# Will this change to a Trainium2 kernel pass its check?

The kernel runs 3 model parts in a row (wan, longf, mobilellm) on the 8 cores of one Trainium2 chip. It is written with Tile and Bass and kept as a source tree under src/, which a build step joins into one file. The check builds it, runs it in the instruction-level simulator with the race detector on, and compares the outputs with a reference. The source before the change passes.

## The change

~~~diff
--- a/src/schedule.py
+++ b/src/schedule.py
@@ -10,7 +10,7 @@
 from src.longf import weights as l_weights
 from src.mobilellm import attend as m_attend, down as m_down, enter as m_enter, output as m_output, plan as m_plan
 from src.mobilellm import up as m_up, weights as m_weights
-from src.wan import attention as w_attention, bias as w_bias, cross, cross_output, down, memkv, mod, norm, output, plan as w_plan, qkv, up
+from src.wan import attention as w_attention, bias as w_bias, cross, cross_output, down, memkv, mod, norm, plan as w_plan, qkv, up
 from src.wan import weights as w_weights
 from src.wan.tokens import own, rows_of
 FIRST, LAST = w_plan.STAGES[0], m_plan.STAGES[-1]
@@ -48,7 +48,6 @@
     mod.spread(kit)
     with section(kit, "cross gain") as s:
         w_bias.load_gain(kit, s)
-    output.run(kit)
     cross.run(kit)
     cross_output.run(kit)
     with section(kit, "longf loads") as s:
--- a/src/wan/bias.py
+++ b/src/wan/bias.py
@@ -14,12 +14,12 @@
         s.load("load_i", kit.sb[name], [(kit.sb[name][:], kit.ins[f"wan_{src}"][:].partition_broadcast(128))])
 def load_down(kit, s):
     s.load("load_f", kit.sb["b_down"], [(kit.sb["b_down"][:], kit.ins["wan_b_down"][:].partition_broadcast(128))])
-def bias_row(kit, psum, name, lo=0, n=384):
+def bias_row(kit, psum, name, lo=0, n=384, loose=False):
     if name in GROUPED:
         row, col = GROUPED[name]
         rhs = kit.sb["brow_g"][row:row + 1, col + lo:col + lo + n]
     else:
         row = 32 * WIDE.index(name)
         rhs = kit.sb["brow"][row:row + 1, lo:lo + n]
-    kit.nc.tensor.matmul(psum, lhsT=kit.sb["ones_sq"][row:row + 1, :], rhs=rhs, start=True, stop=False)
+    kit.nc.tensor.matmul(psum, lhsT=kit.sb["ones_sq"][row:row + 1, :], rhs=rhs, start=True, stop=False, skip_group_check=loose)
 
--- a/src/wan/cross.py
+++ b/src/wan/cross.py
@@ -1,8 +1,8 @@
 from src.common.base import ACT, ALU, AX
 from src.common.lines import section
 from src.common.warm import warm
-from src.wan.query import project
-from src.wan.wide import blocks
+from src.wan import config as C, output, query
+from src.wan.wide import Wide, blocks
 class Cross:
     def __init__(self, kit, s):
         self.kit, self.s, self.topped = kit, s, []
@@ -80,9 +80,10 @@
         self.s.finish(dve, sb[f"cmix{g}"])
 def run(kit):
     sb = kit.sb
-    with section(kit, "wan cross query and attention") as s:
-        x = Cross(kit, s)
-        project(kit, s, x)
+    with section(kit, "wan output and cross-attention") as s:
+        x, w = Cross(kit, s), query.sums(kit, s)
+        query.project(kit, s, x, w, output.run(kit, s, w))
+        co = sums(kit, s)
         warm(kit, s, 2, 14)
         x.exp(0, x.topped[0])
         ready = x.diagonals(0)
@@ -92,15 +93,29 @@
         x.exp(2, x.topped[2])
         ready = x.diagonals(1)
         x.values(0)
-        warm(kit, s, 7, 3)
         x.turn(1, ready)
+        s.pe.after(s.dve, x.mixed[0])
+        s.pe.after(s.act, x.exped[1])
+        for j in range(3):
+            co.step(0, j)
         ready = x.diagonals(2)
         x.values(1)
-        warm(kit, s, 7, 3)
+        s.pe.after(s.act, x.exped[2])
+        co.step(0, 3)
+        co.step(1, 0)
+        co.step(2, 0)
         x.turn(2, ready)
+        co.step(1, 1)
+        co.step(2, 1)
         x.values(2)
+        s.drop("w_co0", hold=True)
+        s.keep("w_co1")
         s.finish(s.dve, sb["stat"], sb["diag4"], sb["cq"])
         s.finish(s.act, sb["p2"], sb["p2_t"])
-        s.finish(s.pe, sb["memkv_all"], sb["p2"], sb["p2_t"], sb["heat"], *(sb[f"q2_t{c}"] for c in range(3)))
+        s.finish(s.pe, sb["memkv_all"], sb["p2"], sb["p2_t"], sb["heat"], *(sb[f"q2_t{c}"] for c in range(3)), *(sb[f"cmix{c}"] for c in range(3)), *kit.ps)
         s.finish(s.dve, sb["p2_t"], sb["ident"], *(sb[f"q2_t{c}"] for c in range(3)))
+BEGUN = (4, 2, 2)
+CO = (7, 0, 1)
+def sums(kit, s, opened=False):
+    return Wide(kit, s, "co", CO, list(range(C.KT)), lambda k: kit.sb[f"cmix{k // 4}"][:, k % 4, :], opened)
 
--- a/src/wan/cross_output.py
+++ b/src/wan/cross_output.py
@@ -3,38 +3,51 @@
 from src.common.lines import section
 from src.common.norms import moments, normalize, rsqrt, stats
 from src.common.warm import warm
-from src.wan import config as C
-from src.wan.wide import cut, wide
+from src.wan import config as C, cross
+from src.wan.wide import cut
 EMPTIER = ("act", "act", "act", "dve", "dve", "dve", "act", "dve", "act", "dve", "act", "dve")
+BANKS = (3, 4, 5, 2)
+PARTS = ((0, 0, 512), (1, 0, 512), (2, 0, 256), (2, 256, 512))
+def matmuls(kit, s):
+    w = cross.sums(kit, s, True)
+    for j in range(2, 6):
+        for c in range(3):
+            if j >= cross.BEGUN[c]:
+                w.step(c, j)
+    ends = [w.end(c, 6, lo, hi) for c, lo, hi in PARTS]
+    w.drop(True, 1)
+    return ends
 def run(kit):
     nc, sb = kit.nc, kit.sb
     with swap(kit, [(sb[f"h2_oth{c}"][:], sb[f"h2{c}"][:]) for c in range(3)]):
         with section(kit, "wan cross output") as s:
             pe, dve, act = s.pe, s.dve, s.act
-            s.claim(dve, sb["x2"], sb["x2_h"])
+            s.claim(dve, sb["x2"], sb["x2_h"], sb["stat"], *(sb[f"h2{c}"] for c in range(3)))
             s.claim(act, *(sb[f"h2{c}"] for c in range(3)))
-            ends = wide(kit, s, "co", list(range(C.KT)), lambda k: sb[f"cmix{k // 4}"][:, k % 4, :], hold=True, bias=False)
+            ends = matmuls(kit, s)
             warm(kit, s, 6, 8)
-            st, x2 = sb["stat"][:, 0:21], sb["x2"][:]
-            for c in range(3):
-                dve.after(pe, ends[c])
-                dve.did(nc.vector.tensor_tensor(out=sb["x2"][:, cut(c)], in0=kit.bank(c), in1=sb["x1"][:, cut(c)], op=ALU.add))
-                s.finish(dve, kit.ps[c // 2])
+            st, x2 = sb["stat"], sb["x2"][:]
+            for (c, lo, hi), end in zip(PARTS, ends):
+                cols = slice(512 * c + lo, 512 * c + hi)
+                dve.after(pe, end)
+                dve.did(nc.vector.tensor_tensor(out=sb["x2"][:, cols], in0=kit.bank(cross.CO[c])[:, lo:hi], in1=sb["x1"][:, cols], op=ALU.add))
+                s.touch(dve, cross.CO[c])
                 dve.after(dve)
-                stats(s, x2, st, c, 3)
-            moments(s, st, 3)
+                for i in range(cols.start // 256, cols.stop // 256):
+                    stats(s, x2, st, i, 6)
+            moments(s, st, 6)
             act.after(dve)
-            rsqrt(s, st[:, 20:21], st[:, 19:20], "eps6")
+            rsqrt(s, st[:, 38:39], st[:, 37:38], "eps6")
             dve.after(act)
-            ready = [normalize(s, sb["x2_h"][:, cut(c)], sb["x2"][:, cut(c)], st[:, 18:19], st[:, 20:21]) for c in range(3)]
+            ready = [normalize(s, sb["x2_h"][:, cut(c)], sb["x2"][:, cut(c)], st[:, 36:37], st[:, 38:39]) for c in range(3)]
+            emptied = {}
             for k in range(C.KT):
                 if k % 4 == 0:
                     pe.after(dve, ready[k // 4])
-                p = kit.bank16((3 + k) % 8)[:, 0:128]
-                if k >= 8:
-                    pe.after(*emptied[k - 8])
-                else:
-                    emptied = {} if k == 0 else emptied
+                bank = BANKS[k % 4]
+                p = kit.bank16(bank)[:, 0:128]
+                if k >= 4:
+                    pe.after(*emptied[k - 4])
                 line = getattr(s, EMPTIER[k])
                 line.after(pe, pe.did(nc.tensor.transpose(p, sb["x2_h"][:, k * 128:(k + 1) * 128], sb["ident"][:])))
                 scale, shift, out = sb["mod"][:, 48 + k:49 + k], sb["mod"][:, 36 + k:37 + k], sb[f"h2{k // 4}"][:, k % 4, :]
@@ -43,8 +56,9 @@
                 else:
                     n = dve.did(nc.vector.tensor_scalar(out=out, in0=p, scalar1=scale, scalar2=shift, op0=ALU.mult, op1=ALU.add))
                 emptied[k] = (line, n)
-                s.finish(line, sb[f"h2{k // 4}"], kit.ps[(3 + k) % 8 // 2])
+                s.touch(line, bank)
+                s.finish(line, sb[f"h2{k // 4}"])
             s.finish(dve, sb["x2"], sb["x1"], sb["x2_h"], sb["stat"], sb["mod"])
             s.finish(act, sb["eps6"])
-            s.finish(pe, *(sb[f"cmix{c}"] for c in range(3)), sb["x2_h"], sb["ident"], sb["heat"])
+            s.finish(pe, *(sb[f"cmix{c}"] for c in range(3)), sb["x2_h"], sb["ident"], sb["heat"], *kit.ps)
 
--- a/src/wan/output.py
+++ b/src/wan/output.py
@@ -1,33 +1,53 @@
 from src.common.base import ACT, ALU
-from src.common.lines import section
-from src.wan.wide import blocks, cut, turn, wide
+from src.wan import config as C
+from src.wan.wide import Wide, blocks, cut, turn
 ORDER = [3 * g + h for h in range(3) for g in range(4)]
+PARTS = ((0, 0, 512), (1, 0, 512), (2, 0, 256), (2, 256, 512))
 def block(kit, k):
     return kit.sb[f"mix_all{k % 3}"][:, 2 * (k // 3):2 * (k // 3) + 2, :]
-def run(kit):
-    nc, sb = kit.nc, kit.sb
-    with section(kit, "wan output") as s:
-        pe, dve, act = s.pe, s.dve, s.act
-        s.claim(dve, sb["x1"], sb["x1_b"])
-        s.claim(act, *(sb[f"x1_t{c}"] for c in range(3)))
-        ends = wide(kit, s, "o", ORDER, lambda k: block(kit, k), True, 4)
-        s.refill(pe, ends[0])
-        for c in range(3):
-            dve.after(pe, ends[c])
-            dve.did(nc.vector.tensor_tensor(out=sb["x1"][:, cut(c)], in0=kit.bank(c), in1=sb["gate2"][:, cut(c)], op=ALU.mult))
-            s.finish(dve, kit.ps[c // 2])
-            dve.after(dve)
-            ready = dve.did(nc.vector.tensor_tensor(out=sb["x1_b"][:, cut(c)], in0=sb["x1"][:, cut(c)], in1=sb["x_own"][:, cut(c)], op=ALU.add))
-            pe.after(dve, ready)
-            p = kit.bank16(3 + c)
-            act.after(pe, turn(kit, s, c, sb["x1_b"], p))
-            act.did(nc.scalar.activation(sb[f"x1_t{c}"][:], blocks(p), ACT.Copy))
-            s.finish(act, kit.ps[(3 + c) // 2], sb[f"x1_t{c}"])
-        for c in range(3):
-            dve.did(nc.vector.tensor_tensor(out=sb["x1"][:, cut(c)], in0=sb["x1"][:, cut(c)], in1=sb["x_own"][:, cut(c)], op=ALU.add))
+def run(kit, s, queries):
+    nc, sb, (pe, dve, act) = kit.nc, kit.sb, (s.pe, s.dve, s.act)
+    s.claim(dve, sb["x1"], sb["x1_b"], sb["q2"], *(sb[f"q2_t{c}"] for c in range(3)))
+    s.claim(act, *(sb[f"x1_t{c}"] for c in range(3)), sb["cq"], sb["p2"], sb["p2_t"])
+    w = Wide(kit, s, "o", (5, 6, 7), ORDER, lambda k: block(kit, k))
+    w.bias()
+    w.all(0, 8)
+    ends = [w.end(c, 8, lo, hi) for c, lo, hi in PARTS]
+    w.drop(hold=True)
+    s.refill(pe, ends[0])
+    ready = []
+    for (c, lo, hi), end in zip(PARTS, ends):
+        cols = slice(512 * c + lo, 512 * c + hi)
+        dve.after(pe, end)
+        dve.did(nc.vector.tensor_tensor(out=sb["x1"][:, cols], in0=kit.bank(5 + c)[:, lo:hi], in1=sb["gate2"][:, cols], op=ALU.mult))
+        s.touch(dve, 5 + c)
         dve.after(dve)
-        for c in range(3):
-            dve.did(nc.vector.tensor_tensor(out=sb["x1"][:, cut(c)], in0=sb["x1"][:, cut(c)], in1=sb["b_co"][:, cut(c)], op=ALU.add))
-        s.finish(dve, sb["x1"], sb["x_own"], sb["gate2"], sb["b_co"])
-        s.finish(pe, *(sb[f"mix_all{h}"] for h in range(3)), sb["brow"], sb["ones_sq"], sb["x1_b"], sb["ident"])
+        ready.append(dve.did(nc.vector.tensor_tensor(out=sb["x1_b"][:, cols], in0=sb["x1"][:, cols], in1=sb["x_own"][:, cols], op=ALU.add)))
+    turned = {}
+    def turned_part(c, k, count, part, last):
+        p = kit.bank16(3 + c % 2)
+        pe.after(dve, ready[part])
+        if c == 2 and k == 8:
+            pe.after(act, turned[0])
+        n = turn(kit, s, k, sb["x1_b"], p[:, 128 * (k % 4):], count)
+        if last:
+            act.after(pe, n)
+            turned[c] = act.did(nc.scalar.activation(sb[f"x1_t{c}"][:], blocks(p), ACT.Copy))
+            s.touch(act, 3 + c % 2)
+    turned_part(0, 0, 4, 0, True)
+    queries.bias()
+    turned_part(1, 4, 4, 1, True)
+    pe.after(act, turned[0])
+    queries.all(0, 2)
+    turned_part(2, 8, 2, 2, False)
+    turned_part(2, 10, 2, 3, True)
+    for c in range(3):
+        dve.did(nc.vector.tensor_tensor(out=sb["x1"][:, cut(c)], in0=sb["x1"][:, cut(c)], in1=sb["x_own"][:, cut(c)], op=ALU.add))
+    dve.after(dve)
+    for c in range(3):
+        dve.did(nc.vector.tensor_tensor(out=sb["x1"][:, cut(c)], in0=sb["x1"][:, cut(c)], in1=sb["b_co"][:, cut(c)], op=ALU.add))
+    s.finish(dve, sb["x1"], sb["x_own"], sb["gate2"], sb["b_co"])
+    s.finish(pe, *(sb[f"mix_all{h}"] for h in range(3)), sb["x1_b"])
+    s.finish(act, *(sb[f"x1_t{c}"] for c in range(3)))
+    return turned
 
--- a/src/wan/plan.py
+++ b/src/wan/plan.py
@@ -1,10 +1,10 @@
 from src.common.base import BF, F32
 from src.wan.config import D, G, H, HALF, HEADS, HT, KT, TILES
-STAGES = ["w_mod", "w_ln", "w_qkv", "w_attn", "w_mix", "w_o", "w_cq", "w_cross", "w_co", "w_up", "w_down", "w_out"]
+STAGES = ["w_mod", "w_ln", "w_q", "w_qkv", "w_attn", "w_mix", "w_o", "w_cq", "w_cross", "w_co", "w_up", "w_down", "w_out"]
 BUFFERS = [
     ("cond_row", [1, 384], BF, "w_mod", "w_mod"), ("cond", [128, 3], BF, "w_mod", "w_attn"),
     ("vec_rows", [93, 128], BF, "w_mod", "w_mod"), ("vecs", [128, 93], F32, "w_mod", "w_up"),
-    ("mod_a", [128, 12], F32, "w_mod", "w_mod"), ("mod_a_row", [12, 1, 128], F32, "w_mod", "w_ln"), ("mod_a_rows", [96, 1, 128], F32, "w_mod", "w_ln"),
+    ("mod_a", [128, 12], F32, "w_mod", "w_mod"), ("mod_a_row", [12, 1, 128], F32, "w_mod", "w_q"), ("mod_a_rows", [96, 1, 128], F32, "w_mod", "w_q"),
     ("mod_b", [128, 24], F32, "w_qkv", "w_qkv"), ("mod_b_row", [12, 2, 128], F32, "w_qkv", "w_attn"), ("mod_b_rows", [96, 2, 128], F32, "w_qkv", "w_attn"),
     ("gate_rows", [12, 2, 128], BF, "w_qkv", "w_attn"),
     ("mod", [128, 72], F32, "w_mod", "w_co"),
@@ -14,14 +14,14 @@
     ("brow", [128, D], BF, "w_attn", "w_cq"), ("brow_g", [128, 768], BF, "w_mod", "w_qkv"),
     ("g_q", [128, G], BF, "w_mod", "w_qkv"), ("g_k", [128, G], BF, "w_mod", "w_qkv"), ("g_ck", [128, G], BF, "w_mod", "w_qkv"),
     ("g_cq", [128, D], BF, "w_attn", "w_cq"),
-    *((f"x_half{j}", [128, 2, D], BF, "w_mod", "w_ln") for j in range(2)), ("ln_stat", [128, 84], F32, "w_ln", "w_ln"), *((f"h_t{b}", [128, KT, 256], BF, "w_ln", "w_qkv") for b in range(2)),
-    ("cos", [128, TILES, 64], BF, "w_mod", "w_ln"), ("sin", [128, TILES, 64], BF, "w_mod", "w_ln"),
-    ("cos2", [128, TILES, 64, 2], BF, "w_ln", "w_qkv"), ("sin2", [128, TILES, 64, 2], BF, "w_ln", "w_qkv"),
-    ("raw", [128, 2, G], BF, "w_qkv", "w_qkv"), ("rope_a", [128, 2, G], BF, "w_qkv", "w_qkv"), ("rope_b", [128, 2, G], BF, "w_qkv", "w_qkv"),
-    ("rot", [128, 2, TILES, G], BF, "w_qkv", "w_qkv"), ("square", [128, 512], BF, "w_qkv", "w_cq"),
-    ("ssq", [128, 9], F32, "w_qkv", "w_qkv"), ("sum_row", [9, 128], F32, "w_qkv", "w_qkv"), ("sum_rows", [72, 128], F32, "w_qkv", "w_qkv"),
-    ("rstd", [128, 9], F32, "w_qkv", "w_qkv"), ("stat", [128, 64], F32, "w_cross", "w_co"),
-    ("diag8", [128, 8, 128], BF, "w_qkv", "w_qkv"), ("diag4", [128, 4, 128], BF, "w_cross", "w_cross"), ("diag_m", [128, 128], BF, "w_qkv", "w_qkv"),
+    *((f"x_half{j}", [128, 2, D], BF, "w_mod", "w_q") for j in range(2)), ("ln_stat", [128, 84], F32, "w_ln", "w_ln"), *((f"h_t{b}", [128, KT, 256], BF, "w_q", "w_qkv") for b in range(2)),
+    ("cos", [128, TILES, 64], BF, "w_mod", "w_q"), ("sin", [128, TILES, 64], BF, "w_mod", "w_q"),
+    ("cos2", [128, TILES, 64, 2], BF, "w_q", "w_qkv"), ("sin2", [128, TILES, 64, 2], BF, "w_q", "w_qkv"),
+    ("raw", [128, 2, G], BF, "w_q", "w_qkv"), ("rope_a", [128, 2, G], BF, "w_q", "w_qkv"), ("rope_b", [128, 2, G], BF, "w_q", "w_qkv"),
+    ("rot", [128, 2, TILES, G], BF, "w_q", "w_qkv"), ("square", [128, 512], BF, "w_q", "w_cq"),
+    ("ssq", [128, 9], F32, "w_q", "w_qkv"), ("sum_row", [9, 128], F32, "w_qkv", "w_qkv"), ("sum_rows", [72, 128], F32, "w_qkv", "w_qkv"),
+    ("rstd", [128, 9], F32, "w_qkv", "w_qkv"), ("stat", [128, 64], F32, "w_o", "w_co"),
+    ("diag8", [128, 8, 128], BF, "w_qkv", "w_qkv"), ("diag4", [128, 4, 128], BF, "w_o", "w_cross"), ("diag_m", [128, 128], BF, "w_qkv", "w_qkv"),
     *((f"k_{o}{h}", [128, 512], BF, "w_qkv", "w_attn") for h in range(HEADS) for o in ("own", "oth")),
     ("v_own", [128, TILES, G], BF, "w_qkv", "w_attn"), ("v_oth", [128, TILES, G], BF, "w_qkv", "w_attn"),
     *((f"q_t{h}", [128, 512], BF, "w_qkv", "w_attn") for h in range(HEADS)),
@@ -30,9 +30,9 @@
     *((f"mix{h}", [128, 8, 64], BF, "w_attn", "w_mix") for h in range(3)), *((f"mix_all{h}", [128, 8, 64], BF, "w_attn", "w_o") for h in range(3)),
     ("x_own", [128, D], BF, "w_attn", "w_o"), ("gate2", [128, D], BF, "w_attn", "w_o"), ("gate5", [128, D], BF, "w_attn", "l_o"),
     ("x1", [128, D], F32, "w_o", "w_up"), ("b_co", [128, D], BF, "w_attn", "w_o"), ("b_down", [128, D], BF, "w_up", "w_up"), ("x1_b", [128, D], BF, "w_o", "w_o"), *((f"x1_t{c}", [128, 4, 128], BF, "w_o", "w_cq") for c in range(3)),
-    ("q2", [128, D], BF, "w_cq", "w_cq"), *((f"q2_t{c}", [128, 4, 128], BF, "w_cq", "w_cross") for c in range(3)), ("cq", [128, 4], F32, "w_cq", "w_cross"),
-    ("p2", [128, H, 256], BF, "w_cross", "w_cross"), ("p2_t", [128, 2 * H, 128], BF, "w_cross", "w_cross"),
-    *((f"cmix{c}", [128, 4, 128], BF, "w_cross", "w_co") for c in range(3)), ("x2", [128, D], F32, "w_co", "l_o"),
+    ("q2", [128, D], BF, "w_o", "w_cq"), *((f"q2_t{c}", [128, 4, 128], BF, "w_o", "w_cross") for c in range(3)), ("cq", [128, 4], F32, "w_o", "w_cross"),
+    ("p2", [128, H, 256], BF, "w_o", "w_cross"), ("p2_t", [128, 2 * H, 128], BF, "w_o", "w_cross"),
+    *((f"cmix{c}", [128, 4, 128], BF, "w_o", "w_co") for c in range(3)), ("x2", [128, D], F32, "w_co", "l_o"),
     ("x2_h", [128, D], BF, "w_co", "w_co"), *((f"h2{o}{c}", [128, 4, 128], BF, "w_co", "w_up") for c in range(3) for o in ("", "_oth")),
     ("hid", [128, HT, 256], BF, "w_up", "l_o"), ("x2g", [128, 384], F32, "w_down", "l_o"),
     *((f"part{i}{o}", [128, HALF], BF, "w_down", "l_o") for i in range(2) for o in ("", "_oth")),
--- a/src/wan/query.py
+++ b/src/wan/query.py
@@ -1,39 +1,52 @@
 from src.common.base import ACT, ALU, AX
 from src.common.norms import rsqrt
 from src.wan import config as C
-from src.wan.wide import blocks, cut, turn, wide
-def project(kit, s, cross):
+from src.wan.wide import Wide, blocks, cut, turn
+TAIL = 6
+def sums(kit, s):
+    return Wide(kit, s, "cq", (0, 1, 2), list(range(C.KT)), lambda k: kit.sb[f"x1_t{k // 4}"][:, k % 4, :])
+def project(kit, s, cross, w, turned):
     nc, sb = kit.nc, kit.sb
     pe, dve, act = s.pe, s.dve, s.act
     total = sb["cq"][:, 3:4]
-    ends = wide(kit, s, "cq", list(range(C.KT)), lambda k: sb[f"x1_t{k // 4}"][:, k % 4, :])
-    ready, squared, turned = [], [], []
+    w.all(2, 4)
+    pe.after(act, turned[1])
+    w.all(4, C.KT - TAIL)
+    pe.after(act, turned[2])
+    ends = [w.end(c, C.KT - TAIL) for c in range(3)]
+    w.drop()
+    ready, squared, topped = [], [], []
     for c in range(3):
         dve.after(pe, ends[c])
         ready.append(dve.did(nc.vector.tensor_tensor(out=sb["q2"][:, cut(c)], in0=kit.bank(c), in1=sb["g_cq"][:, cut(c)], op=ALU.mult)))
         act.after(dve, ready[c])
         act.after(act)
         squared.append(act.did(nc.scalar.activation(sb["square"][:, 0:512], kit.bank(c), ACT.Square, accum_out=sb["cq"][:, c:c + 1])))
+    turns, scored = [], {}
     for c, bank in enumerate((3, 0, 1)):
         pe.after(dve, ready[c])
         if c:
             pe.after(act, squared[bank])
-        turned.append(turn(kit, s, c, sb["q2"], kit.bank16(bank)))
-    for c, bank in enumerate((3, 0, 1)):
-        dve.after(pe, turned[c])
+        turns.append(turn(kit, s, 4 * c, sb["q2"], kit.bank16(bank)))
+    def scores(c, bank):
+        dve.after(pe, turns[c])
         pe.after(dve, dve.did(nc.vector.tensor_copy(sb[f"q2_t{c}"][:], blocks(kit.bank16(bank)))))
         if c == 2:
             pe.after(act, squared[1])
-        turned.append(cross.scores(c))
-        if c == 1:
-            dve.after(act, squared[2])
-            act.after(dve, dve.did(nc.vector.tensor_reduce(out=total, in_=sb["cq"][:, 0:3], axis=AX.X, op=ALU.add)))
-            scaled = rsqrt(s, total, total, "eps6", 1.0 / C.D)
-    for c in range(3):
-        cross.top(c, turned[3 + c])
-        if c == 0:
-            dve.after(act, scaled)
-            dve.did(nc.vector.tensor_scalar(out=total, in0=total, scalar1=C.SCALE, scalar2=None, op0=ALU.mult))
+        scored[c] = cross.scores(c)
+    scores(0, 3)
+    scores(1, 0)
+    dve.after(act, squared[2])
+    act.after(dve, dve.did(nc.vector.tensor_reduce(out=total, in_=sb["cq"][:, 0:3], axis=AX.X, op=ALU.add)))
+    scaled = rsqrt(s, total, total, "eps6", 1.0 / C.D)
+    cross.top(0, scored[0])
+    dve.after(act, scaled)
+    dve.did(nc.vector.tensor_scalar(out=total, in0=total, scalar1=C.SCALE, scalar2=None, op0=ALU.mult))
+    dve.after(dve)
+    cross.topped.append(cross.scale(0))
+    scores(2, 1)
+    for c in range(1, 3):
+        cross.top(c, scored[c])
         dve.after(dve)
         cross.topped.append(cross.scale(c))
     s.finish(dve, sb["g_cq"])
--- a/src/wan/wide.py
+++ b/src/wan/wide.py
@@ -1,34 +1,31 @@
 from src.wan import config as C
 from src.wan.bias import bias_row
-def wide(kit, s, name, order, lhs, hold=False, tail=6, bias=True):
-    nc, views = kit.nc, {}
-    def weights(j):
-        if j // 2 not in views:
-            views[j // 2] = s.weights(f"w_{name}{j // 2}")
-        return views[j // 2]
-    def step(j, c):
-        w = weights(j)[:, j % 2, c * 512:(c + 1) * 512]
-        return nc.tensor.matmul(kit.bank(c), lhsT=lhs(order[j]), rhs=w, start=j == 0 and not bias, stop=j == C.KT - 1)
-    for c in range(3 * bias):
-        bias_row(kit, kit.bank(c), f"b_{name}", c * 512, 512)
-    for j in range(C.KT - tail):
+class Wide:
+    def __init__(self, kit, s, name, banks, order, lhs, opened=False):
+        self.kit, self.s, self.name, self.banks, self.order, self.lhs, self.opened, self.views = kit, s, name, banks, order, lhs, opened, {}
+    def bias(self):
         for c in range(3):
-            last = step(j, c)
-        if j % 2:
-            s.pe.did(last)
-            s.drop(f"w_{name}{j // 2}", hold=hold)
-    ends = []
-    for c in range(3):
-        for j in range(C.KT - tail, C.KT):
-            last = step(j, c)
-        ends.append(s.pe.did(last))
-    for i in range((C.KT - tail) // 2, C.KT // 2):
-        s.drop(f"w_{name}{i}", hold=hold)
-    return ends
-def turn(kit, s, c, src, psum):
-    for j in range(4):
-        k = 4 * c + j
-        last = kit.nc.tensor.transpose(psum[:, j * 128:(j + 1) * 128], src[:, k * 128:(k + 1) * 128], kit.sb["ident"][:])
+            bias_row(self.kit, self.kit.bank(self.banks[c]), f"b_{self.name}", c * 512, 512, True)
+        self.opened = True
+    def step(self, c, j, lo=0, hi=512):
+        if j // 2 not in self.views:
+            self.views[j // 2] = self.s.weights(f"w_{self.name}{j // 2}")
+        w = self.views[j // 2][:, j % 2, c * 512 + lo:c * 512 + hi]
+        return self.kit.nc.tensor.matmul(self.kit.bank(self.banks[c])[:, lo:hi], lhsT=self.lhs(self.order[j]), rhs=w, start=j == 0 and not self.opened, stop=j == C.KT - 1, skip_group_check=True)
+    def all(self, lo, hi):
+        for j in range(lo, hi):
+            for c in range(3):
+                self.step(c, j)
+    def end(self, c, first, lo=0, hi=512):
+        for j in range(first, C.KT):
+            last = self.step(c, j, lo, hi)
+        return self.s.pe.did(last)
+    def drop(self, hold=False, first=0):
+        for i in range(first, C.KT // 2):
+            self.s.drop(f"w_{self.name}{i}", hold=hold)
+def turn(kit, s, k, src, psum, count=4):
+    for j in range(count):
+        last = kit.nc.tensor.transpose(psum[:, j * 128:(j + 1) * 128], src[:, (k + j) * 128:(k + j + 1) * 128], kit.sb["ident"][:])
     return s.pe.did(last)
 def cut(c, n=512):
     return slice(c * n, (c + 1) * n)
~~~

## Review

The change merges the attention output, cross query, cross attention and the start of the cross output sums into one section and shifts plan stages. How do claim, finish, touch, drop, keep, weights, refill and did work in src/common/lines.py?

~~~text
$ cat -n src/common/lines.py | sed -n '1,80p'
1	from contextlib import contextmanager
2	class Line:
3	    def __init__(self, engine, sem):
4	        self.engine, self.sem, self.n = engine, sem, 0
5	    def did(self, inst, by=1):
6	        inst.then_inc(self.sem, by)
7	        self.n += by
8	        return self.n
9	    def after(self, line, n=None):
10	        self.engine.wait_ge(line.sem, line.n if n is None else n)
11	class Section:
12	    def __init__(self, kit):
13	        nc, sem = kit.nc, kit.sems
14	        self.kit, self.done, self.loaded, self.read, self.groups, self.touched, self.recent = kit, {}, {}, {}, {}, {}, []
15	        self.pe, self.dve, self.act = Line(nc.tensor, sem["pe"]), Line(nc.vector, sem["dve"]), Line(nc.scalar, sem["act"])
16	        self.pool, self.sp = Line(nc.gpsimd, sem["pool"]), Line(nc.sync, sem["sp"])
17	    def finish(self, line, *tensors, n=None):
18	        self.done.setdefault((line.sem, line.n if n is None else n), []).extend(t[:] for t in tensors)
19	    def claim(self, line, *tensors):
20	        line.engine.clobber_nop([line.engine.lower_ap(t[:]) for t in tensors])
21	    def touch(self, line, *banks):
22	        for bank in banks:
23	            self.touched[line.sem, bank // 2] = line.n
24	    def load(self, group, tensor, parts, engine=None, reads=()):
25	        engine = engine or self.kit.nc.sync
26	        sem = self.kit.sems[group]
27	        entry = self.groups.setdefault(group, [sem, 0, []])
28	        for dst, src in parts:
29	            engine.dma_start(out=dst, in_=src).then_inc(sem, 16)
30	            entry[1] += 16
31	        entry[2] += [tensor, *reads]
32	    def weights(self, name, line=None):
33	        stream = self.kit.stream
34	        slot = stream.slot(name)
35	        if slot in self.loaded:
36	            (line or self.pe).engine.wait_ge(stream.sems[slot], self.loaded[slot])
37	        return stream.get(name)
38	    def drop(self, name, line=None, n=None, hold=False):
39	        stream, line = self.kit.stream, line or self.pe
40	        self.read[stream.slot(name)] = (line, line.n if n is None else n)
41	        stream.release(name)
42	        if not hold:
43	            self.refill()
44	    def release(self, name):
45	        self.kit.stream.release(name)
46	    def refill(self, line=None, n=None, upto=None, pace=None):
47	        stream = self.kit.stream
48	        if line:
49	            self.sp.after(line, n)
50	        while (slot := stream.free(upto)) is not None:
51	            if slot in self.read:
52	                self.sp.after(*self.read[slot])
53	            if pace and len(self.recent) >= pace:
54	                self.sp.engine.wait_ge(*self.recent[-pace])
55	            self.loaded[slot] = stream.issue(self.loaded.get(slot, 0))
56	            self.recent.append((stream.sems[slot], self.loaded[slot]))
57	    def prefetch(self, count):
58	        stream = self.kit.stream
59	        for _ in range(count):
60	            slot = stream.free(None)
61	            self.loaded[slot] = stream.issue()
62	    def keep(self, *names, line=None):
63	        stream, line = self.kit.stream, line or self.pe
64	        for name in names:
65	            self.read[stream.slot(name)] = (line, line.n)
66	    def close(self):
67	        stream = self.kit.stream
68	        for slot, (line, n) in self.read.items():
69	            if slot not in self.loaded:
70	                self.finish(line, stream.slots[slot], n=n)
71	        for (sem, pair), n in self.touched.items():
72	            self.done.setdefault((sem, n), []).append(self.kit.ps[pair][:])
73	        for line in (self.pe, self.dve, self.act, self.pool, self.sp):
74	            if line.n:
75	                self.done.setdefault((line.sem, line.n), [])
76	        for sem, n, tensors in self.groups.values():
77	            self.done.setdefault((sem, n), []).extend(t[:] for t in tensors)
78	        for slot, n in self.loaded.items():
79	            self.done.setdefault((stream.sems[slot], n), []).append(stream.slots[slot][:])
80	@contextmanager
~~~

Section.close in src/common/lines.py lists what each semaphore count guards, and touch keeps one count per semaphore and bank pair. How does section() open and end a critical section?

~~~text
$ cat -n src/common/lines.py | sed -n '78,85p'
78	        for slot, n in self.loaded.items():
79	            self.done.setdefault((stream.sems[slot], n), []).append(stream.slots[slot][:])
80	@contextmanager
81	def section(kit, name):
82	    s = Section(kit)
83	    with kit.tc.tile_critical(name=name, done=s.done):
84	        yield s
85	        s.close()
~~~

The diff shows part of src/wan/cross.py only. What do diagonals, values, turn, scores, top, exp and scale read, write, wait for and put in which PSUM banks?

~~~text
$ cat -n src/wan/cross.py | sed -n '1,80p'
1	from src.common.base import ACT, ALU, AX
2	from src.common.lines import section
3	from src.common.warm import warm
4	from src.wan.query import project
5	from src.wan.wide import blocks
6	class Cross:
7	    def __init__(self, kit, s):
8	        self.kit, self.s, self.topped = kit, s, []
9	        self.exped, self.emptied, self.mixed, self.turned = {}, {}, {}, {}
10	    def pair(self, g):
11	        return self.kit.pair((2, 3, 0)[g])
12	    def scores(self, g):
13	        pe, sb, p = self.s.pe, self.kit.sb, self.pair(g)
14	        for j in range(4):
15	            h = 4 * g + j
16	            keys = sb["memkv_all"][:, 2 * (h // 3):2 * (h // 3) + 2, h % 3, :]
17	            last = pe.engine.matmul(p[:, j * 256:(j + 1) * 256], lhsT=sb[f"q2_t{g}"][:, j, :], rhs=keys, start=True, stop=True)
18	        return pe.did(last)
19	    def top(self, g, scored):
20	        dve, st = self.s.dve, self.kit.sb["stat"]
21	        top = st[:, 4 * g:4 * g + 4]
22	        dve.after(self.s.pe, scored)
23	        dve.did(dve.engine.tensor_reduce(out=top, in_=self.pair(g).rearrange("p (a b) -> p a b", a=4), axis=AX.X, op=ALU.max, negate=True))
24	        self.s.touch(dve, (4, 6, 0)[g])
25	    def scale(self, g):
26	        top = self.kit.sb["stat"][:, 4 * g:4 * g + 4]
27	        return self.s.dve.did(self.s.dve.engine.tensor_scalar(out=top, in0=top, scalar1=self.kit.sb["cq"][:, 3:4], scalar2=None, op0=ALU.mult))
28	    def exp(self, g, topped):
29	        act, sb = self.s.act, self.kit.sb
30	        st, p = sb["stat"], self.pair(g)
31	        act.after(self.s.dve, topped)
32	        for j in range(4):
33	            h = 4 * g + j
34	            self.exped[g] = act.did(act.engine.activation(
35	                sb["p2"][:, h, :], p[:, j * 256:(j + 1) * 256], ACT.Exp, scale=sb["cq"][:, 3:4], bias=st[:, h:h + 1], accum_out=st[:, 12 + h:13 + h]))
36	        self.s.touch(act, (4, 6, 0)[g])
37	    def diagonals(self, g):
38	        dve, sb = self.s.dve, self.kit.sb
39	        inverse = sb["stat"][:, 24 + 4 * g:28 + 4 * g]
40	        dve.after(self.s.act, self.exped[g])
41	        dve.did(dve.engine.reciprocal(out=inverse, in_=sb["stat"][:, 12 + 4 * g:16 + 4 * g]))
42	        dve.after(dve)
43	        if g >= 1:
44	            dve.after(self.s.pe, self.turned[g - 1])
45	        for j in range(4):
46	            n = dve.did(dve.engine.tensor_scalar(out=sb["diag4"][:, j, :], in0=sb["ident"][:], scalar1=inverse[:, j:j + 1], scalar2=None, op0=ALU.mult))
47	        return n
48	    def turn(self, g, ready):
49	        pe, act, dve, sb = self.s.pe, self.s.act, self.s.dve, self.kit.sb
50	        pe.after(dve, ready)
51	        if g >= 1:
52	            pe.after(act, self.emptied[g - 1][0])
53	            pe.after(dve, self.emptied[g - 1][1])
54	        t, out = self.kit.pair(1), sb["p2_t"][:, 8 * g:8 * g + 8, :]
55	        for b in range(8):
56	            last = pe.engine.matmul(t[:, b * 128:(b + 1) * 128], lhsT=sb["p2"][:, 4 * g + b // 2, b % 2 * 128:b % 2 * 128 + 128], rhs=sb["diag4"][:, b // 2, :], start=True, stop=True)
57	            if b == 3:
58	                first = pe.did(last)
59	        self.turned[g] = pe.did(last)
60	        act.after(pe, first)
61	        a = act.did(act.engine.activation(out[:, 0:4, :], blocks(t[:, 0:512]), ACT.Copy))
62	        dve.after(pe, self.turned[g])
63	        self.s.touch(act, 2)
64	        self.emptied[g] = (a, dve.did(dve.engine.tensor_copy(out[:, 4:8, :], blocks(t[:, 512:1024]))))
65	        self.s.touch(dve, 2)
66	    def values(self, g):
67	        pe, dve, sb = self.s.pe, self.s.dve, self.kit.sb
68	        o = self.kit.bank((4, 6, 5)[g])
69	        pe.after(self.s.act, self.exped[min(g, 1)])
70	        pe.after(self.s.act, self.emptied[g][0])
71	        for j in range(4):
72	            h = 4 * g + j
73	            if j == 2:
74	                pe.after(dve, self.emptied[g][1])
75	            for t in range(2):
76	                last = pe.engine.matmul(o[:, j * 128:(j + 1) * 128], lhsT=sb["memkv_all"][:, 2 * (h // 3) + t, 3 + h % 3, :], rhs=sb["p2_t"][:, 2 * h + t, :], start=t == 0, stop=t == 1)
77	        dve.after(pe, pe.did(last))
78	        self.mixed[g] = dve.did(dve.engine.tensor_copy(sb[f"cmix{g}"][:], blocks(o)))
79	        self.s.touch(dve, (4, 6, 5)[g])
80	        self.s.finish(dve, sb[f"cmix{g}"])
~~~

values() puts cmix sums in banks 4, 6, 5 and scores() uses pairs 2, 3, 0. Open hazards: bank 7 or 1 read while its other half is summed, co sums in banks 7, 0, 1 against exp. The sections use kit.bank, kit.bank16, kit.pair and kit.ps. How does src/common/base.py map these to the PSUM tensors?

~~~text
$ cat -n src/common/base.py | sed -n '1,30p'
1	from concourse import bass, mybir
2	BF, F32, U8 = mybir.dt.bfloat16, mybir.dt.float32, mybir.dt.uint8
3	ALU, ACT, AX = mybir.AluOpType, mybir.ActivationFunctionType, mybir.AxisListType
4	PE, DVE, SCALAR, POOL, SP = (
5	    mybir.EngineType.PE, mybir.EngineType.DVE, mybir.EngineType.Activation, mybir.EngineType.Pool, mybir.EngineType.SP,
6	)
7	CORES = 8
8	GROUPS = [list(range(CORES))]
9	EXP_SET, RSQRT_SET = "natural_log_exp_and_others", "abs_reciprocal_sqrt_and_small"
10	HEADS_FROM = 2
11	SIZE = {BF: 2, F32: 4, U8: 1}
12	def nbytes(shape, dtype):
13	    n = SIZE[dtype]
14	    for d in shape[1:]:
15	        n *= d
16	    return n
17	class Kit:
18	    def __init__(self, tc, ins, outs):
19	        self.tc, self.nc, self.ins, self.outs = tc, tc.nc, ins, outs
20	        self.sb, self.stream, self.turn, self.collected = None, None, 0, 0
21	    def bank(self, b):
22	        return self.ps[b // 2][:, (b % 2) * 512:(b % 2) * 512 + 512]
23	    def pair(self, p):
24	        return self.ps[p][:, :]
25	    def bank16(self, b):
26	        return self.bank(b).bitcast(BF)
27	def head_group(pid):
28	    return (pid + 6 - HEADS_FROM) % 6
29	def ds(start, size):
30	    return bass.ds(start, size)
~~~

Left open: the claims of the merged section, which omit stat, diag4 and cmix. What do the pages say of tile_critical, clobber_nop and skip_group_check?

~~~text
$ grep -rnE 'tile_critical|clobber_nop|skip_group_check' docs
(library or docs, not printed)
~~~

The search pointed to docs/trainium-docs/programming-models/02-tile.md, lines 118 to 180, for sections with done lists and clobber_nop. Which engine waits at the entry of such a section, per instruction or per engine, and what does an unlisted tensor get?

~~~text
$ cat -n docs/trainium-docs/programming-models/02-tile.md | sed -n '114,184p'
(library or docs, not printed)
~~~

The earlier search pointed to docs/trainium-docs/memories/02-psum.md, lines 156 to 169 and 226, on start bits and the group lint. Do start=False matmuls on half of a bank, and a DVE read of the other half, obey the rules there?

~~~text
$ cat -n docs/trainium-docs/memories/02-psum.md | sed -n '128,186p'
(library or docs, not printed)
~~~

Line 169 of 02-psum.md says that in the simulator's group check a matmul with skip_group_check=True opens no group. Line 183 of 02-psum.md heads a section on bank collisions: does a DVE read of half a bank collide with PE writes to the other half?

~~~text
$ cat -n docs/trainium-docs/memories/02-psum.md | sed -n '183,232p'
(library or docs, not printed)
~~~

Line 206 of 02-psum.md rules that unordered accesses of two engines to one bank and quadrant raise PsumBankConflict whatever their bytes; in the diff, DVE reads columns 0 to 255 of bank 7 after ends[2], before PE's part for columns 256 to 511 is awaited. Which library lines state how the conflict is decided?

~~~text
$ grep -rnE 'PsumBankConflict|psum_bank_conflict|bank_conflict|PSUM_COLLISION' lib/concourse
(library or docs, not printed)
~~~

The library grep pointed to lib/concourse/race_detector.pyi line 44. What does the stub say of when PsumBankConflict is raised, and is it of a class that the detector can leave out?

~~~text
$ cat -n lib/concourse/race_detector.pyi | sed -n '1,80p'
(library or docs, not printed)
~~~

The stub confirms that any unordered pair of two engines on one bank and quadrant conflicts, reads included. Does the check report the unordered accesses of PE and DVE to the bank that is summed in halves?

## Verdict

1. The change merges output, cross query and cross attention and starts the co sums early. It cuts the tail of the third 512-column sum in two: PARTS has (2, 0, 256) and (2, 256, 512), both in bank 7 in output.py and bank 1 in cross_output.py.
2. Before, the third sum had one end and DVE waited for ends[2], so PE had finished the bank. Now PE issues the second half right after ends[2] without waiting for DVE, and DVE reads columns 0 to 255 after ends[2] alone. Nothing orders that read against the second half's writes to columns 256 to 511. 02-psum.md line 206 and race_detector.pyi lines 44 to 49 make this PsumBankConflict, whatever the bytes. It fires.
3. Early co sums: bank 7 waits for exped[1], banks 0 and 1 for exped[2], cmix0 for mixed[0] (cross.py diff, scores and exp lines 12 to 36). Closed.
4. Query sums: banks 4 to 7 are read before scores through ready and turned; bank 2 is covered because DVE waits for squared[2] before the q2_t2 copy that scores(2) awaits. Closed.
5. Ring: w_co0 is dropped and w_co1 kept at the count of values(2), behind their matmuls (lines.py 38 to 65). Closed.
6. Half-bank bits: bias or j 0 starts the whole bank, and the lint is off. Closed.

Forecast: data race.

## The check

~~~text
tile_stack_wan_longf_mobilellm.py: 49 modules, 2632 lines
E   concourse.bass_interp.WorkerRaceCondition: Worker process crashed during simulation: 1 (exit code 1), 2 (exit code 1), 3 (exit code 1), 4 (exit code 1), 5 (exit code 1), 6 (exit code 1), 7 (exit code 1), 8 (exit code 1)
E   Worker 1 raised bass_rust.PsumBankConflict: PSUM bank conflict (core 0): DVE READ(ps3) and the earlier PE WRITE(ps3) both use PSUM bank 7, partitions 0-31, and nothing orders them: the earlier instruction is PE instruction #679 and engine DVE is only synchronized with PE instructions through #675. Two engines may not access one 2048-byte PSUM bank within the same 32-partition quadrant at the same time, reads included and whether or not their bytes overlap (here partitions 0-127 on PE and 0-127 on DVE): the bank is one single-ported RAM per partition and the hardware does not arbitrate. On trn2 the NEFF runs to completion and NRT reports TRAINIUM_NC_ERROR_TYPE_PSUM_COLLISION (NRT_EXEC_COMPLETED_WITH_ERR, code 1004), a colliding read can return corrupted data and a colliding Activation or DVE write is mostly dropped; measured for every pairing of a PE write, an Activation read or write and a DVE read or write in one block, clean across quadrants and across banks. Order the two with a semaphore wait, or put them on different banks. (neuron-cc's scheduler fences such pairs, in a pass
E   Prior Instruction I-2339 :  PE Matmult out=[dt.float32@ps3_set+768:[[1024, 128], [1, 256]]] in=[dt.bfloat16@timed_kernel/ring0_94_set+2816:[[3072, 128], [1, 256]], dt.bfloat16@timed_kernel/mix_all2_136_set+384:[[512, 128], [1, 128]]] start_tensor_calc=False stop_tensor_calc=True tile_size=(128, 128) tile_position=(0, 0)  update:S[pe]++1 layer=timed_kernel
E   Current Instruction I-2370 : DVE TensorTensor wait:S[pe]>=114 out=[dt.float32@timed_kernel/x1_153_set+1024:[[1536, 128], [1, 256]]] in=[dt.float32@ps3_set+512:[[1024, 128], [1, 256]], dt.bfloat16@timed_kernel/gate2_176_set+1024:[[1536, 128], [1, 256]]] op=AluOpType.mult  update:S[dve]++1 layer=timed_kernel
E   Prior WRITE AP: PhysicalAccessPattern(ap=[[1024, 128], [1, 256]], offset=768, dtype=dt.float32, dynamic_ap_info=None, memref='ps3', memsetref='ps3_set', shape_register=None, bass_ap=None)
E   Current READ AP: PhysicalAccessPattern(ap=[[1024, 128], [1, 256]], offset=512, dtype=dt.float32, dynamic_ap_info=None, memref='ps3', memsetref='ps3_set', shape_register=None, bass_ap=None)
E   Prior Instruction Traceback:
E     File "test_sim_stack_wan_longf_mobilellm.py", line 1161, in test_tile_stack_wan_longf_mobilellm
E       _rtest()
E     File "test_sim_stack_wan_longf_mobilellm.py", line 867, in test_tile_stack_wan_longf_mobilellm
E       _ret = tile_stack_wan_longf_mobilellm_kernel(tc, ins, outs)
E     File "src/main.py:7, in tile_stack_wan_longf_mobilellm_kernel
E       schedule__run(tc, ins, outs)
E     File "src/schedule.py:102, in schedule__run
E       schedule__wan_layer(kit, y0)
E     File "src/schedule.py:51, in schedule__wan_layer
E       wan_cross__run(kit)
E     File "src/wan/cross.py:85, in wan_cross__run
E       wan_query__project(kit, s, x, w, wan_output__run(kit, s, w))
E     File "src/wan/output.py:15, in wan_output__run
E       ends = [w.end(c, 8, lo, hi) for c, lo, hi in wan_output__PARTS]
E     File "src/wan/wide.py:21, in end
E       last = self.step(c, j, lo, hi)
E     File "src/wan/wide.py:14, in step
E       return self.kit.nc.tensor.matmul(self.kit.bank(self.banks[c])[:, lo:hi], lhsT=self.lhs(self.order[j]), rhs=w, start=j == 0 and not self.opened, stop=j == wan_config__KT - 1, skip_group_check=True)
E   Current Instruction Traceback:
E     File "test_sim_stack_wan_longf_mobilellm.py", line 1161, in test_tile_stack_wan_longf_mobilellm
E       _rtest()
E     File "test_sim_stack_wan_longf_mobilellm.py", line 867, in test_tile_stack_wan_longf_mobilellm
E       _ret = tile_stack_wan_longf_mobilellm_kernel(tc, ins, outs)
E     File "src/main.py:7, in tile_stack_wan_longf_mobilellm_kernel
E       schedule__run(tc, ins, outs)
E     File "src/schedule.py:102, in schedule__run
E       schedule__wan_layer(kit, y0)
E     File "src/schedule.py:51, in schedule__wan_layer
E       wan_cross__run(kit)
E     File "src/wan/cross.py:85, in wan_cross__run
E       wan_query__project(kit, s, x, w, wan_output__run(kit, s, w))
E     File "src/wan/output.py:22, in wan_output__run
E       dve.did(nc.vector.tensor_tensor(out=sb["x1"][:, cols], in0=kit.bank(5 + c)[:, lo:hi], in1=sb["gate2"][:, cols], op=common_base__ALU.mult))
E   (The other workers' errors are in this exception's `raised`, and on stderr.)
1 failed
~~~

## Finding the cause

The check did report it: DVE read of bank 7 against the earlier PE write of columns 256 to 511, with DVE synchronized to PE instruction 675 and the write being 679. cross_output.py repeats the pattern in bank 1. Does the kernel pass once both halves wait for the last end?

PsumBankConflict names a DVE read of ps3 at offset 512, which is bank 7 columns 0 to 255, and the earlier PE write at offset 768, columns 256 to 511, with the DVE wait at pe 114. In src/wan/output.py PARTS splits the third sum into (2, 0, 256) and (2, 256, 512), both in bank 7. The list ends issues both groups without a wait, and ahead of that read the loop waits with dve.after(pe, end) for the first group alone. PE instruction 679 in the second group is therefore unordered with the read; DVE is synchronized through 675. The PARTS line and that per-part wait in the change set it off. src/wan/cross_output.py has the same split for bank cross.CO[2], which is bank 1, so it would likely be reported next.

~~~diff
--- a/src/wan/cross_output.py
+++ b/src/wan/cross_output.py
@@ -29,7 +29,7 @@
             st, x2 = sb["stat"], sb["x2"][:]
             for (c, lo, hi), end in zip(PARTS, ends):
                 cols = slice(512 * c + lo, 512 * c + hi)
-                dve.after(pe, end)
+                dve.after(pe, ends[-1] if c == 2 else end)
                 dve.did(nc.vector.tensor_tensor(out=sb["x2"][:, cols], in0=kit.bank(cross.CO[c])[:, lo:hi], in1=sb["x1"][:, cols], op=ALU.add))
                 s.touch(dve, cross.CO[c])
                 dve.after(dve)
--- a/src/wan/output.py
+++ b/src/wan/output.py
@@ -18,7 +18,7 @@
     ready = []
     for (c, lo, hi), end in zip(PARTS, ends):
         cols = slice(512 * c + lo, 512 * c + hi)
-        dve.after(pe, end)
+        dve.after(pe, ends[-1] if c == 2 else end)
         dve.did(nc.vector.tensor_tensor(out=sb["x1"][:, cols], in0=kit.bank(5 + c)[:, lo:hi], in1=sb["gate2"][:, cols], op=ALU.mult))
         s.touch(dve, 5 + c)
         dve.after(dve)
~~~

DVE now starts on either half of bank 7 or bank 1 after the last group of PE has ended, so the bank conflict goes at both places. The merged section and the early co sums stay. The check likely passes.

~~~text
tile_stack_wan_longf_mobilellm.py: 49 modules, 2632 lines
E   concourse.bass_interp.WorkerRaceCondition: Worker process crashed during simulation: 1 (exit code 1), 2 (exit code 1), 3 (exit code 1), 4 (exit code 1), 5 (exit code 1), 6 (exit code 1), 7 (exit code 1), 8 (exit code 1)
E   Worker 1 raised bass_rust.RaceCondition: Single-core race (core 0)
E   WRITE(timed_kernel/x1_153) without proper synchronization with prior op READ(timed_kernel/x1_153) which is DVE instruction #170, but this WRITE is only synchronized with DVE instructions through #169.
E   Prior Instruction I-2376 : DVE TensorTensor wait:S[dve]>=169 out=[dt.bfloat16@timed_kernel/x1_b_232_set+1280:[[1536, 128], [1, 256]]] in=[dt.float32@timed_kernel/x1_153_set+1280:[[1536, 128], [1, 256]], dt.bfloat16@timed_kernel/x_own_180_set+1280:[[1536, 128], [1, 256]]] op=AluOpType.add  update:S[dve]++1 layer=timed_kernel
E   Current Instruction I-2412 : DVE TensorTensor out=[dt.float32@timed_kernel/x1_153_set+1024:[[1536, 128], [1, 512]]] in=[dt.float32@timed_kernel/x1_153_set+1024:[[1536, 128], [1, 512]], dt.bfloat16@timed_kernel/x_own_180_set+1024:[[1536, 128], [1, 512]]] op=AluOpType.add  update:S[dve]++1 layer=timed_kernel
E   Prior READ AP: PhysicalAccessPattern(ap=[[1536, 128], [1, 256]], offset=1280, dtype=dt.float32, dynamic_ap_info=None, memref='timed_kernel/x1_153', memsetref='timed_kernel/x1_153_set', shape_register=None, bass_ap=None)
E   Current WRITE AP: PhysicalAccessPattern(ap=[[1536, 128], [1, 512]], offset=1024, dtype=dt.float32, dynamic_ap_info=None, memref='timed_kernel/x1_153', memsetref='timed_kernel/x1_153_set', shape_register=None, bass_ap=None)
E   Shadow view of prior READ:956
E   Shadow view of current WRITE:970
E   Prior Instruction Traceback:
E     File "test_sim_stack_wan_longf_mobilellm.py", line 1161, in test_tile_stack_wan_longf_mobilellm
E       _rtest()
E     File "test_sim_stack_wan_longf_mobilellm.py", line 867, in test_tile_stack_wan_longf_mobilellm
E       _ret = tile_stack_wan_longf_mobilellm_kernel(tc, ins, outs)
E     File "src/main.py:7, in tile_stack_wan_longf_mobilellm_kernel
E       schedule__run(tc, ins, outs)
E     File "src/schedule.py:102, in schedule__run
E       schedule__wan_layer(kit, y0)
E     File "src/schedule.py:51, in schedule__wan_layer
E       wan_cross__run(kit)
E     File "src/wan/cross.py:85, in wan_cross__run
E       wan_query__project(kit, s, x, w, wan_output__run(kit, s, w))
E     File "src/wan/output.py:25, in wan_output__run
E       ready.append(dve.did(nc.vector.tensor_tensor(out=sb["x1_b"][:, cols], in0=sb["x1"][:, cols], in1=sb["x_own"][:, cols], op=common_base__ALU.add)))
E   Current Instruction Traceback:
E     File "test_sim_stack_wan_longf_mobilellm.py", line 1161, in test_tile_stack_wan_longf_mobilellm
E       _rtest()
E     File "test_sim_stack_wan_longf_mobilellm.py", line 867, in test_tile_stack_wan_longf_mobilellm
E       _ret = tile_stack_wan_longf_mobilellm_kernel(tc, ins, outs)
E     File "src/main.py:7, in tile_stack_wan_longf_mobilellm_kernel
E       schedule__run(tc, ins, outs)
E     File "src/schedule.py:102, in schedule__run
E       schedule__wan_layer(kit, y0)
E     File "src/schedule.py:51, in schedule__wan_layer
E       wan_cross__run(kit)
E     File "src/wan/cross.py:85, in wan_cross__run
E       wan_query__project(kit, s, x, w, wan_output__run(kit, s, w))
E     File "src/wan/output.py:45, in wan_output__run
E       dve.did(nc.vector.tensor_tensor(out=sb["x1"][:, wan_wide__cut(c)], in0=sb["x1"][:, wan_wide__cut(c)], in1=sb["x_own"][:, wan_wide__cut(c)], op=common_base__ALU.add))
E   caused by RuntimeError: in instruction I-2412: OpDebugInfo(OpDebugInfoData { op_name: None, tensorizer_id: None, filename: Some("tile_stack_wan_longf_mobilellm.py"), lineno: Some(1908), bass_funcname: Some("wan_output__run"), kernel_name: Some("test_tile_stack_wan_longf_mobilellm:timed_kernel"), 
E   (The other workers' errors are in this exception's `raised`, and on stderr.)
1 failed
~~~

The kernel did not pass, yet the bank conflict is gone: the report is now a race of DVE with itself on x1, where the read at offset 1280 of 256 columns is instruction 170 and the write at offset 1024 of 512 columns is synchronized through 169. Does a wait of DVE for itself before the x_own loop in output.py clear it?

RaceCondition names a WRITE of x1 by the addition in the x_own loop, src/wan/output.py line 45, and a prior READ of x1 by the last x1_b addition, line 25. The read is DVE instruction 170 over columns 1280 to 1535; the write covers columns 1024 to 1535 and is synchronized through 169, because the last dve.after(dve) stands before the read. Before the change both used cut(2), the same 512 columns, with no wait either, and that version passed. The change's PARTS line halves the third read while the loop keeps cut(c), so the patterns differ and the missing wait is reported. A dve.after(dve) ahead of the loop covers instruction 170.

~~~diff
--- a/src/wan/output.py
+++ b/src/wan/output.py
@@ -41,6 +41,7 @@
     queries.all(0, 2)
     turned_part(2, 8, 2, 2, False)
     turned_part(2, 10, 2, 3, True)
+    dve.after(dve)
     for c in range(3):
         dve.did(nc.vector.tensor_tensor(out=sb["x1"][:, cut(c)], in0=sb["x1"][:, cut(c)], in1=sb["x_own"][:, cut(c)], op=ALU.add))
     dve.after(dve)
~~~

The write of x1 in the x_own loop is ordered behind the x1_b reads, so the reported race goes. With both banks of the halves already ordered, the check likely passes, though a later race hidden so far cannot be ruled out.

~~~text
tile_stack_wan_longf_mobilellm.py: 49 modules, 2633 lines
Relative error of output 0 in the simulator: 2.555e-03
Relative error of output 1 in the simulator: 5.157e-03
Relative error of output 2 in the simulator: 6.212e-03
1 passed
~~~

The fix was run again with one part left out at a time (lines of the changed kernel):
- src/wan/cross_output.py:32: needed; without it: E   concourse.bass_interp.WorkerRaceCondition: Worker process crashed during simulation: 1 (exit code 1), 2 (exit code 1), 3 (exit code 1), 4 (exit code 1), 5 (exit code 1), 6 (exit code 1), 8 (exit c
- src/wan/output.py:21: needed; without it: E   concourse.bass_interp.WorkerRaceCondition: Worker process crashed during simulation: 1 (exit code 1), 2 (exit code 1), 3 (exit code 1), 5 (exit code 1), 6 (exit code 1), 7 (exit code 1), 8 (exit c
- src/wan/output.py:44: needed; without it: E   concourse.bass_interp.WorkerRaceCondition: Worker process crashed during simulation: 1 (exit code 1), 2 (exit code 1), 3 (exit code 1), 4 (exit code 1), 5 (exit code 1), 6 (exit code 1), 7 (exit c

## Why

In src/wan/output.py, PARTS splits the tail of the third output sum into two column groups, both in bank 7 (ps3). DVE read the first group once semaphore pe showed that group's end, while PE wrote the second group unordered with the read: PsumBankConflict. With both files waiting for ends[-1], the next report was another race; leaving out either wait again gave WorkerRaceCondition, cut off before any bank is named.

The first try slipped in expecting a pass from the bank waits alone: the last x1_b read of x1 was DVE instruction 170, and the x_own loop's write was synchronized through 169. With dve.after(dve) before that loop, the check passed.

In these runs, a DVE read of the third output sum behind its first column group's end alone failed, and one behind that sum's last matmul held.

Read before the verdict: src/common/lines.py:1-80, src/common/lines.py:78-85, src/wan/cross.py:1-80, src/common/base.py:1-30, docs/trainium-docs/programming-models/02-tile.md:114-184, docs/trainium-docs/memories/02-psum.md:128-186, docs/trainium-docs/memories/02-psum.md:183-232, lib/concourse/race_detector.pyi:1-80.
